# Will this change to a Trainium2 kernel pass its check?

The kernel runs 3 model parts in a row (tinyllama, hgrn, minicpm2) on the 8 cores of one Trainium2 chip. It is written with Tile and Bass and kept as a source tree under src/, which a build step joins into one file. The check builds it, runs it in the instruction-level simulator with the race detector on, and compares the outputs with a reference. The source before the change passes.

## The change

~~~diff
--- a/src/common/stream.py
+++ b/src/common/stream.py
@@ -1,7 +1,7 @@
 from src.common.order import Mark
 class Load:
-    def __init__(self, name, shape, pieces, calm=False):
-        self.name, self.shape, self.pieces, self.calm = name, shape, pieces, calm
+    def __init__(self, name, shape, pieces, calm=False, aside=()):
+        self.name, self.shape, self.pieces, self.calm, self.aside, self.aside_mark = name, shape, pieces, calm, aside, None
         self.after, self.freed, self.mark, self.tile = [], None, None, None
     def bytes(self):
         n = 2
@@ -58,6 +58,13 @@
             else:
                 self.sent += 1
                 x.mark = self._send(x, x.pieces, self.sems[self.sent % self.SEMS])
+    def send_aside(self, engine, *names):
+        for x in (self.loads[n] for n in names):
+            assert not x.after and x.aside_mark is None, x.name
+            sem = self.cx.tc.alloc_semaphore(x.name + "_aside")
+            for part, source in x.aside:
+                engine.dma_start(out=part(x.tile), in_=source).then_inc(sem, 16)
+            x.aside_mark = Mark(sem, 16 * len(x.aside))
     def _send(self, x, pieces, sem):
         sp, count = self.cx.nc.sync, self.counts.get(sem.name, 0)
         if count:
@@ -73,8 +80,8 @@
     def get(self, name):
         self.advance()
         x = self.loads[name]
-        assert x.mark is not None, f"{name} has not been sent for"
-        return x.tile, x.mark
+        assert x.mark is not None and (x.aside_mark or not x.aside), f"{name} has not been sent for"
+        return x.tile, [x.mark, x.aside_mark] if x.aside else x.mark
     def free(self, name, *marks):
         self.loads[name].freed = marks
         self.advance()
--- a/src/schedule.py
+++ b/src/schedule.py
@@ -41,6 +41,7 @@
     run(entries[0])
     t_weights.rotary(cx, t.p, slice(1, 3))
     cx.consts.load_own()
+    cx.stream.send_aside(cx.nc.scalar, "w_gate", "w_up")
     cx.exchange.open()
     t.own.load()
     t_weights.own_columns(cx, t.p)
@@ -73,10 +74,12 @@
     keep_warm(cx, 2, "wo")
     step(attends[1])
     t.own.turn()
-    step(x1s[0], attends[2])
-    run(x1s[0], attends[1], outputs[1])
+    run(x1s[0])
+    step(attends[2])
+    run(attends[1], outputs[1])
     step(attends[2], attends[2])
     run(attends[2], outputs[2])
+    keep_warm(cx, 10, "w_gate")
     t_in.join_columns(cx, t)
     weave(ins[0], x1s[1], pause(3), x1s[2])
     t.vectors.load(t.vectors.cleared)
@@ -101,9 +104,9 @@
     gates, h.x1s = ([f(cx, h, i) for i in three] for f in (h_gates.gates, h_output.finish))
     part = cx.exchange.ends("part")
     weave(gates[0], pause(4), t.ends[2])
+    t_out.send_rows(cx, t)
     h.msg_free, h.flow_free = cx.exchange.ends("y0"), [t.y0[2]]
     weave(gates[1], pause(4), h_output.output(cx, h, 0, 0, *part))
-    t_out.send_rows(cx, t)
     weave(gates[2], pause(2), h.x1s[0])
     run(h_output.output(cx, h, 1, 1, *part))
 def recurrence_feed_forward(cx, h):
--- a/src/tinyllama/ffn_in.py
+++ b/src/tinyllama/ffn_in.py
@@ -12,9 +12,9 @@
     if b == 2 * WHOLE:
         half, _ = cx.stream.get("gu_half")
         return (lambda k: half[:, k, :]), s.half
-    w, here = cx.stream.get(("w_gate", "w_up")[b % 2])
-    c = 128 * (b // 2)
-    return (lambda k: w[:, k, c : c + 128]), here
+    up, c = (b // 4, b % 4) if b < 8 else (b - 8, 4)
+    w, here = cx.stream.get(("w_gate", "w_up")[up])
+    return (lambda k: w[:, k, 128 * c : 128 * c + 128]), here
 def ffn_in(cx, s, i):
     nc, p = cx.nc, s.p
     x, arrived = p.x1all[i], s.x1all[i]
@@ -25,7 +25,7 @@
     marks = {}
     for b in range(2 * WHOLE + 1):
         block, here = _block(cx, s, b)
-        (bank, free), at = ((g, u)[b % 2], b // 2) if b < 8 else (rest, b - 8)
+        (bank, free), at = ((g, u)[b // 4], b % 4) if b < 8 else (rest, b - 8)
         waits = [*free, here, arrived]
         marks[b] = cx.pe.tick(chain(cx, bank.f[:, T * at : T * at + T], [(block(k), x_tiles[k]) for k in range(16)], {0: waits}))
         if b == 4:
--- a/src/tinyllama/weights.py
+++ b/src/tinyllama/weights.py
@@ -8,7 +8,7 @@
     x = [Load(f"x{i}", [128, D], [(lambda t: t[:], ins["x"][T * i : T * i + T, :])]) for i in range(TILES)]
     view = lambda n: ins[n].rearrange("(p j) n -> p (j n)", j=STEP)
     qkv = [Load(n, [128, 16, w], [(lambda t: t[:].rearrange("p j n -> p (j n)"), view(n))]) for n, w in (("w_q", QUERY), ("w_k", KEYS), ("w_v", KEYS))]
-    gu = [Load(n, [128, 16, FF], _rows_of_x1(ins[n])) for n in ("w_gate", "w_up")]
+    gu = [Load(n, [128, 16, FF], *(lambda low, high: (low, False, high))(*_rows_of_x1(ins[n]))) for n in ("w_gate", "w_up")]
     down = ins["w_down"][0 : 128 * WHOLE, :].rearrange("(k p) n -> p k n", p=128)
     wd = [Load(f"wd{j}", [128, 2, D], cut([(lambda t: t[:], down[:, 2 * j : 2 * j + 2, :])], 1), calm=True) for j in range(2)]
     wd.append(Load("wd2", [128, 2, D], [(lambda t: t[:, 0, :], down[:, 4, :]), (lambda t: t[0:HALF, 1, :], ins["w_down"][128 * WHOLE : FF, :])], calm=True))
@@ -23,10 +23,11 @@
         *wd,
     ]
 def _rows_of_x1(w):
-    out = [(lambda t: t[:].rearrange("p (c h) n -> p c h n", h=2)[:, :, 0], w[0:NEXT_D, :].rearrange("(c r) n -> r c n", r=NEXT)[0:128])]
+    out = [], []
     for c in range(8):
+        out[0].append((lambda t, c=c: t[:, 2 * c], w[NEXT * c : NEXT * c + 128, :]))
         for h, row in enumerate((NEXT * c + 128, NEXT_D + REST * c)):
-            out.append((lambda t, c=c, h=h: t[64 * h : 64 * h + 64, 2 * c + 1], w[row : row + REST, :]))
+            out[h].append((lambda t, c=c, h=h: t[64 * h : 64 * h + 64, 2 * c + 1], w[row : row + REST, :]))
     return out
 def gain_pieces(ins):
     return [(0, slice(0, D), ins["g_a"][:])]
~~~

## Review

The diff makes Load carry an aside list, and send_aside issues DMAs on an engine with its own semaphore, whose mark joins the one from the stream. The question for src/common/stream.py: how are tiles allocated, when is x.after empty, how are semaphores shared, and when does a tile get sent?

~~~text
$ cat -n src/common/stream.py | sed -n '1,80p'
1	from src.common.order import Mark
2	class Load:
3	    def __init__(self, name, shape, pieces, calm=False):
4	        self.name, self.shape, self.pieces, self.calm = name, shape, pieces, calm
5	        self.after, self.freed, self.mark, self.tile = [], None, None, None
6	    def bytes(self):
7	        n = 2
8	        for x in self.shape[1:]:
9	            n *= x
10	        return -(-n // 32) * 32
11	class Pad:
12	    def __init__(self, size):
13	        self.size = size
14	class Gate:
15	    def __init__(self, mark):
16	        self.mark = mark
17	class Stream:
18	    SEMS = 14
19	    def __init__(self, cx, loads):
20	        self.cx, self.queue = cx, [x for x in loads if not isinstance(x, Pad)]
21	        self.loads = {x.name: x for x in loads if isinstance(x, Load)}
22	        self.sems = [cx.tc.alloc_semaphore(f"stream{k}") for k in range(self.SEMS)]
23	        self.calm_sems = [cx.tc.alloc_semaphore(f"calm{k}") for k in range(2)]
24	        self.counts, self.sent = {}, 0
25	        size = cx.arena.end["ring"] - cx.arena.start["ring"]
26	        head, live = 0, []
27	        for x in loads:
28	            if isinstance(x, Pad):
29	                head += x.size
30	            if not isinstance(x, Load):
31	                continue
32	            if head + x.bytes() > size:
33	                head = 0
34	            lo, hi = head, head + x.bytes()
35	            x.after = [y for a, b, y in live if a < hi and lo < b]
36	            left = [(a, min(b, lo), y) for a, b, y in live if a < lo] + [(max(a, hi), b, y) for a, b, y in live if b > hi]
37	            live = left + [(lo, hi, x)]
38	            x.tile = cx.arena.tile("ring", x.name, x.shape, at=lo)
39	            head = hi
40	    def advance(self):
41	        cx, nc = self.cx, self.cx.nc
42	        while self.queue and self._may_go(self.queue[0]):
43	            x = self.queue.pop(0)
44	            if isinstance(x, Gate):
45	                cx.hold(nc.sync, x.mark())
46	                continue
47	            if callable(x):
48	                x()
49	                continue
50	            if not x.pieces:
51	                x.mark = [m for y in x.after for m in y.freed]
52	                continue
53	            for y in x.after:
54	                cx.hold(nc.sync, *y.freed)
55	            if x.calm:
56	                for n, piece in enumerate(x.pieces):
57	                    x.mark = [x.mark[-1] if n else None, self._send(x, [piece], self.calm_sems[n % 2])]
58	            else:
59	                self.sent += 1
60	                x.mark = self._send(x, x.pieces, self.sems[self.sent % self.SEMS])
61	    def _send(self, x, pieces, sem):
62	        sp, count = self.cx.nc.sync, self.counts.get(sem.name, 0)
63	        if count:
64	            self.cx.hold(sp, Mark(sem, count))
65	        for part, source in pieces:
66	            source = source(sp) if callable(source) else source
67	            sp.dma_start(out=part(x.tile), in_=source).then_inc(sem, 16)
68	            count += 16
69	        self.counts[sem.name] = count
70	        return Mark(sem, count)
71	    def _may_go(self, x):
72	        return x.mark() is not None if isinstance(x, Gate) else callable(x) or all(y.freed is not None for y in x.after)
73	    def get(self, name):
74	        self.advance()
75	        x = self.loads[name]
76	        assert x.mark is not None, f"{name} has not been sent for"
77	        return x.tile, x.mark
78	    def free(self, name, *marks):
79	        self.loads[name].freed = marks
80	        self.advance()
~~~

Lines 28-39 of src/common/stream.py set x.after from ring offsets, and lines 48-60 send a Load on nc.sync once its predecessors are freed; stream semaphores rotate over 14. The diff also edits src/tinyllama/weights.py. Which loads and pads precede w_gate and w_up, and which rows does each piece fill?

~~~text
$ cat -n src/tinyllama/weights.py | sed -n '1,70p'
1	from concourse import bass
2	from src.common.order import Mark
3	from src.common.rows import cut, plain
4	from src.common.stream import Load, Pad
5	from src.common.types import ALU
6	from src.tinyllama.config import D, FF, HALF, KEYS, NEXT, NEXT_D, OWN, QUERY, REST, STEP, T, TILES, WHOLE
7	def loads(cx, ins):
8	    x = [Load(f"x{i}", [128, D], [(lambda t: t[:], ins["x"][T * i : T * i + T, :])]) for i in range(TILES)]
9	    view = lambda n: ins[n].rearrange("(p j) n -> p (j n)", j=STEP)
10	    qkv = [Load(n, [128, 16, w], [(lambda t: t[:].rearrange("p j n -> p (j n)"), view(n))]) for n, w in (("w_q", QUERY), ("w_k", KEYS), ("w_v", KEYS))]
11	    gu = [Load(n, [128, 16, FF], _rows_of_x1(ins[n])) for n in ("w_gate", "w_up")]
12	    down = ins["w_down"][0 : 128 * WHOLE, :].rearrange("(k p) n -> p k n", p=128)
13	    wd = [Load(f"wd{j}", [128, 2, D], cut([(lambda t: t[:], down[:, 2 * j : 2 * j + 2, :])], 1), calm=True) for j in range(2)]
14	    wd.append(Load("wd2", [128, 2, D], [(lambda t: t[:, 0, :], down[:, 4, :]), (lambda t: t[0:HALF, 1, :], ins["w_down"][128 * WHOLE : FF, :])], calm=True))
15	    return [
16	        x[0],
17	        *qkv,
18	        *x[1:],
19	        Load("wo", [128, 2, D], plain(ins["w_o"])),
20	        Pad(5632),
21	        *gu,
22	        Load("gu_half", [128, 16, 2 * HALF], []),
23	        *wd,
24	    ]
25	def _rows_of_x1(w):
26	    out = [(lambda t: t[:].rearrange("p (c h) n -> p c h n", h=2)[:, :, 0], w[0:NEXT_D, :].rearrange("(c r) n -> r c n", r=NEXT)[0:128])]
27	    for c in range(8):
28	        for h, row in enumerate((NEXT * c + 128, NEXT_D + REST * c)):
29	            out.append((lambda t, c=c, h=h: t[64 * h : 64 * h + 64, 2 * c + 1], w[row : row + REST, :]))
30	    return out
31	def gain_pieces(ins):
32	    return [(0, slice(0, D), ins["g_a"][:])]
33	def own_pieces(cx, ins):
34	    g = ins["g_m"]
35	    return [
36	        (0, slice(0, 128), lambda e: g[bass.ds(cx.pid(e) * NEXT, 128)]),
37	        (1, slice(0, 64), lambda e: g[bass.ds(cx.pid(e) * NEXT + 128, 64)]),
38	        (1, slice(64, 128), lambda e: g[bass.ds(cx.pid(e) * REST + NEXT_D, 64)]),
39	    ]
40	def own_columns(cx, p):
41	    pool, sem = cx.nc.gpsimd, cx.tc.alloc_semaphore("xown_in")
42	    x, pid = cx.inputs("tinyllama")["x"].rearrange("(i p) n -> p i n", p=T), cx.pid(cx.nc.gpsimd)
43	    pool.dma_start(out=p.xown[:, :, 0:NEXT], in_=x[:, :, bass.ds(pid * NEXT, NEXT)]).then_inc(sem, 16)
44	    pool.dma_start(out=p.xown[:, :, NEXT:OWN], in_=x[:, :, bass.ds(pid * REST + NEXT_D, REST)]).then_inc(sem, 16)
45	    p.xown_in = Mark(sem, 32)
46	def rotary(cx, p, tiles):
47	    ins, sem = cx.inputs("tinyllama"), cx.tc.alloc_semaphore(f"rotary{tiles.start}_in")
48	    for j, n in enumerate(("cos", "sin")):
49	        src = ins[n].rearrange("(i p) e -> p i e", p=128)[:, tiles]
50	        cx.nc.scalar.dma_start(out=p.cs[:, tiles, j, :], in_=src).then_inc(sem, 16)
51	    p.cs_in[tiles.start] = Mark(sem, 32)
52	def shape_rotary(cx, p, tiles):
53	    dve = cx.nc.vector
54	    cx.hold(dve, p.cs_in[tiles.start])
55	    for h in range(2):
56	        half = slice(32 * h, 32 * h + 32)
57	        cx.dve.tick(dve.tensor_copy(p.cos[:, tiles, half], p.cs[:, tiles, 0, :]))
58	        end = cx.dve.tick(dve.tensor_scalar(p.sin[:, tiles, half], p.cs[:, tiles, 1, :], (-1.0, 1.0)[h], None, ALU.mult))
59	    p.ready.update({i: end for i in range(tiles.start, tiles.stop)})
~~~

src/schedule.py moves the order of steps and sends the aside early. The question: what stands before the new send_aside?

~~~text
$ cat -n src/schedule.py | sed -n '1,80p'
1	from src.common.context import Context
2	from src.common.order import at_gap, pause, run, step, weave
3	from src.common.pipes import warm
4	from src.hgrn import ffn_in as h_in, ffn_out as h_out, gates as h_gates, output as h_output, weights as h_weights
5	from src.minicpm2 import cache as m_cache, entry as m_entry, ffn as m_ffn, output as m_output, project as m_project
6	from src.minicpm2 import scores as m_scores, values as m_values, warm as m_warm, weights as m_weights
7	from src.states import states
8	from src.tinyllama import attend as t_attend, entry as t_entry, ffn_in as t_in, ffn_out as t_out, output as t_output
9	from src.tinyllama import project as t_project, weights as t_weights
10	def build(tc, ins, outs):
11	    cx = Context(tc, ins, outs)
12	    with cx.stack:
13	        t, h, m = states(cx)
14	        with cx.critical("prompt"):
15	            prompt(cx, t, h, m)
16	        with cx.critical("recurrence"):
17	            recurrence(cx, t, h)
18	            recurrence_feed_forward(cx, h)
19	            arrived(cx, t.p.mixed, t.rows)
20	        store(cx, outs[0], t.p.mixed)
21	        tc.no_sync_barrier()
22	        with cx.critical("decode_attention"):
23	            decode_attention(cx, h, m)
24	        with cx.critical("decode_hidden"):
25	            decode_hidden(cx, h, m)
26	        store(cx, outs[1], h.p.parts)
27	        tc.no_sync_barrier()
28	        with cx.critical("decode_last"):
29	            m_ffn.ffn_out(cx, m)
30	            cx.exchange.finish()
31	            arrived(cx, [m.p.y2all], [m.y2all])
32	        cx.nc.sync.dma_start(out=outs[2][:, :], in_=flat(m.p.y2all))
33	def prompt(cx, t, h, m):
34	    three = range(3)
35	    projects, attends, outputs, x1s, ins, outs, t.ends = ([f(cx, t, i) for i in three] for f in (t_project.project, t_attend.attend, t_output.output, t_output.finish, t_in.ffn_in, t_out.ffn_out, t_out.finish))
36	    entries = [t_entry.entry(cx, t, i) for i in three]
37	    cx.stream.advance()
38	    t.vectors.clear()
39	    cx.consts.identity(t.gains.load, lambda: t_weights.rotary(cx, t.p, slice(0, 1)), cx.consts.load_mask)
40	    t.gains.turn()
41	    run(entries[0])
42	    t_weights.rotary(cx, t.p, slice(1, 3))
43	    cx.consts.load_own()
44	    cx.exchange.open()
45	    t.own.load()
46	    t_weights.own_columns(cx, t.p)
47	    x, here = cx.stream.get("x0")
48	    warm(cx, 8, x[:, 0:512], here)
49	    cx.stream.free("x0", *t.x_read[0], cx.pe.now())
50	    t_weights.shape_rotary(cx, t.p, slice(0, 1))
51	    step(projects[0], projects[0])
52	    cx.consts.shape_mask()
53	    keep_warm(cx, 9)
54	    run(projects[0])
55	    keep_warm(cx, 3)
56	    step(attends[0], entries[1], entries[1], attends[0])
57	    t_weights.shape_rotary(cx, t.p, slice(1, 3))
58	    keep_warm(cx, 2)
59	    step(projects[1], attends[0])
60	    run(entries[1])
61	    cx.stream.free("x1", *t.x_read[1])
62	    step(projects[1])
63	    run(attends[0])
64	    step(entries[2])
65	    keep_warm(cx, 3)
66	    run(outputs[0], projects[1])
67	    step(entries[2], projects[2], attends[1])
68	    run(entries[2])
69	    cx.stream.free("x2", *t.x_read[2])
70	    step(projects[2], attends[1])
71	    keep_warm(cx, 7, "wo")
72	    run(projects[2])
73	    keep_warm(cx, 2, "wo")
74	    step(attends[1])
75	    t.own.turn()
76	    step(x1s[0], attends[2])
77	    run(x1s[0], attends[1], outputs[1])
78	    step(attends[2], attends[2])
79	    run(attends[2], outputs[2])
80	    t_in.join_columns(cx, t)
~~~

Lines 15-30 of src/tinyllama/weights.py show the ring order and that half h=1 fills partitions 64-127 of odd blocks; lines 72-80 of src/schedule.py show the old step order. What follows in the schedule up to the moved send_rows and the definition of keep_warm?

~~~text
$ cat -n src/schedule.py | sed -n '80,159p'
80	    t_in.join_columns(cx, t)
81	    weave(ins[0], x1s[1], pause(3), x1s[2])
82	    t.vectors.load(t.vectors.cleared)
83	    h_weights.bias(cx, h.p)
84	    m_weights.rotary(cx, m.p)
85	    run(ins[1])
86	    t.vectors.turn()
87	    h_weights.forget_bias(cx, h)
88	    m_weights.shape_rotary(cx, m.p)
89	    run(ins[2])
90	    run(outs[0])
91	    run(outs[1])
92	    weave(outs[2], pause(1), t.ends[0])
93	    run(t.ends[1])
94	def keep_warm(cx, count, name="w_q"):
95	    w, here = cx.stream.get(name)
96	    warm(cx, count, w[:].rearrange("p k n -> p (k n)")[:, 0:512], here)
97	def recurrence(cx, t, h):
98	    three = range(3)
99	    h.glu_done, h.trail_free = t.glu_done, [t.down[2]]
100	    h_gates.join_columns(cx, h)
101	    gates, h.x1s = ([f(cx, h, i) for i in three] for f in (h_gates.gates, h_output.finish))
102	    part = cx.exchange.ends("part")
103	    weave(gates[0], pause(4), t.ends[2])
104	    h.msg_free, h.flow_free = cx.exchange.ends("y0"), [t.y0[2]]
105	    weave(gates[1], pause(4), h_output.output(cx, h, 0, 0, *part))
106	    t_out.send_rows(cx, t)
107	    weave(gates[2], pause(2), h.x1s[0])
108	    run(h_output.output(cx, h, 1, 1, *part))
109	def recurrence_feed_forward(cx, h):
110	    ins = [h_in.ffn_in(cx, h, i) for i in range(3)]
111	    out = lambda i, slot, *before: h_out.ffn_out(cx, h, i, slot, *cx.exchange.ends(*before))
112	    weave(ins[0], h_output.output(cx, h, 2, 0, *cx.exchange.ends("s0")), pause(4), h.x1s[1])
113	    run(out(0, 1, "s1"))
114	    weave(ins[1], pause(5), h.x1s[2])
115	    run(out(1, 0, "s2"))
116	    h_out.finish(cx, h, 0)
117	    run(ins[2])
118	    weave(out(2, 1, "half0"), pause(2), at_gap(h_out.finish, cx, h, 1))
119	    cx.stream.free("h_wd", cx.pe.now())
120	def decode_attention(cx, h, m):
121	    keys = m_cache.turn_keys(cx, m)
122	    for _ in range(5):
123	        step(keys)
124	    h_out.finish(cx, h, 2)
125	    m.y1, m.early_free, m.hidden_free = h.y1[2], [h.x1[2]], cx.pe.now()
126	    m_entry.entry(cx, m)
127	    m_project.clear_queries(cx, m)
128	    run(keys)
129	    m_warm.warm_up(cx, m, 16)
130	    h_out.send_rows(cx, h, (0, 1))
131	    m_project.project(cx, m)
132	    m_warm.warm_up(cx, m, 4)
133	    m_scores.scores(cx, m)
134	    m_warm.warm_up(cx, m, 10)
135	    m_values.values(cx, m)
136	    m_warm.warm_up(cx, m, 16)
137	    m_output.output(cx, m)
138	    m_warm.warm_up(cx, m, 14)
139	def decode_hidden(cx, h, m):
140	    h_out.send_rows(cx, h, (2,), m.mixall, m.x1all)
141	    m_ffn.ffn_in(cx, m)
142	    m_warm.warm_up(cx, m, 12)
143	    arrived(cx, h.p.parts, [*h.rows, m.hall])
144	def arrived(cx, tiles, marks):
145	    sp = cx.nc.sync
146	    cx.hold(sp, *marks)
147	    sp.clobber_nop([sp.lower_ap(t[:]) for t in tiles])
148	def flat(tile):
149	    return tile[:].rearrange("p c n -> p (c n)")
150	def store(cx, out, tiles):
151	    for i, t in enumerate(tiles):
152	        cx.nc.sync.dma_start(out=out[128 * i : 128 * i + 128, :], in_=flat(t))
~~~

The same lines of src/schedule.py leave open how the changed block order meets banks and column joins, so the diff's src/tinyllama/ffn_in.py comes next. Which readers wait on which marks[b], and who consumes the w_gate and w_up marks there?

~~~text
$ cat -n src/tinyllama/ffn_in.py | sed -n '1,75p'
1	from src.common.glu import glu_columns
2	from src.common.norm import gathered_root, row
3	from src.common.pipes import chain
4	from src.tinyllama.config import D, FF, HALF, T, WHOLE
5	def join_columns(cx, s):
6	    half, room = cx.stream.get("gu_half")
7	    for j, n in enumerate(("w_gate", "w_up")):
8	        w, here = cx.stream.get(n)
9	        cx.hold_pool(here, *room)
10	        s.half = cx.pool.tick(cx.nc.gpsimd.tensor_copy(half[:, :, HALF * j : HALF * j + HALF], w[:, :, 128 * WHOLE : FF]))
11	def _block(cx, s, b):
12	    if b == 2 * WHOLE:
13	        half, _ = cx.stream.get("gu_half")
14	        return (lambda k: half[:, k, :]), s.half
15	    w, here = cx.stream.get(("w_gate", "w_up")[b % 2])
16	    c = 128 * (b // 2)
17	    return (lambda k: w[:, k, c : c + 128]), here
18	def ffn_in(cx, s, i):
19	    nc, p = cx.nc, s.p
20	    x, arrived = p.x1all[i], s.x1all[i]
21	    cols = p.cols[:, 9 + 3 * (i % 2) : 12 + 3 * (i % 2)]
22	    r = gathered_root(cx, cols, x[:], 8, D, 128, arrived)
23	    x_tiles = [x[:, k // 2, T * (k % 2) : T * (k % 2) + T] for k in range(16)]
24	    g, u, rest = (cx.arena.wide.take() for _ in range(3))
25	    marks = {}
26	    for b in range(2 * WHOLE + 1):
27	        block, here = _block(cx, s, b)
28	        (bank, free), at = ((g, u)[b % 2], b // 2) if b < 8 else (rest, b - 8)
29	        waits = [*free, here, arrived]
30	        marks[b] = cx.pe.tick(chain(cx, bank.f[:, T * at : T * at + T], [(block(k), x_tiles[k]) for k in range(16)], {0: waits}))
31	        if b == 4:
32	            line = row(cx, p.row[i][:], cols[:, 2:3], r)
33	        if b == 7:
34	            blocks = lambda v: v.rearrange("p (b t) -> p b t", t=T)
35	            read, s.glu_done = glu_columns(cx, p.glu, blocks(p.hid[i][:, 0:512]), blocks(g[0].f), blocks(u[0].f), p.row[i][:], 4, 128, marks[7], line, s.glu_done)
36	            cx.arena.wide.give(g[0], read)
37	            cx.arena.wide.give(u[0], read)
38	        if b < 2 * WHOLE:
39	            yield
40	    if i == 2:
41	        for load in ("w_gate", "w_up", "gu_half"):
42	            cx.stream.free(load, marks[2 * WHOLE])
43	    f, hid, one = rest[0].f, p.hid[i], lambda v: v.unsqueeze(1)
44	    glu_columns(cx, p.glu, one(hid[:, 512:640]), one(f[:, 0:128]), one(f[:, 128:256]), p.row[i][:], 1, 128, marks[10], line, s.glu_done)
45	    read, s.glu_done = glu_columns(cx, p.glu, one(hid[0:64, 640:768]), one(f[0:64, 256:384]), one(f[64:128, 256:384]), p.row[i][:], 1, 64, cx.dve.now())
46	    cx.arena.wide.give(rest[0], read)
47	    s.hid[i] = s.glu_done
~~~

The first line of src/common/stream.py imports Mark from src.common.order, and the diff now returns a list from get for w_gate and w_up. The question: does a hold accept nested lists of marks, and how do step, run, weave and pause move the generators that the diff reorders?

~~~text
$ cat -n src/common/order.py | sed -n '1,80p'
1	from collections import namedtuple
2	Mark = namedtuple("Mark", "sem value section", defaults=(None,))
3	class Progress:
4	    def __init__(self, cx, name):
5	        self.cx, self.sem, self.count = cx, cx.tc.alloc_semaphore(name), 0
6	    def tick(self, inst):
7	        inst.then_inc(self.sem, 1)
8	        self.count += 1
9	        return self.now()
10	    def now(self):
11	        return Mark(self.sem, self.count, self.cx.section) if self.count else None
12	class Holds:
13	    def __init__(self, cx):
14	        self.cx, self.passed = cx, {}
15	    def __call__(self, engine, *marks):
16	        for m in marks:
17	            if isinstance(m, list):
18	                self(engine, *m)
19	                continue
20	            if m is None or m.section not in (None, self.cx.section):
21	                continue
22	            key = engine.engine, m.sem.name, m.section
23	            if self.passed.get(key, 0) < m.value:
24	                engine.wait_ge(m.sem, m.value)
25	                self.passed[key] = m.value
26	def run(*stages):
27	    for s in stages:
28	        for _ in s:
29	            pass
30	def step(*stages):
31	    for s in stages:
32	        next(s, None)
33	def pause(gaps):
34	    for _ in range(gaps):
35	        yield
36	def at_gap(stage, *args):
37	    stage(*args)
38	    yield
39	def weave(main, *others):
40	    left = list(others)
41	    for _ in main:
42	        while left:
43	            if next(left[0], left) is left:
44	                left.pop(0)
45	                continue
46	            break
47	    run(*left)
~~~

Lines 17-25 of src/common/order.py unfold nested lists and wait on marks without a section, so the two-part mark survives a hold; ffn_in lines 26-46 keep each column with its bank. Line 106 of src/schedule.py moves send_rows; imported t_out is ffn_out: what does send_rows read, write and wait on?

~~~text
$ cat -n src/tinyllama/ffn_out.py | sed -n '1,80p'
1	from src.common.norm import squares
2	from src.common.pipes import turn_out
3	from src.common.reduce import add_parts, groups_of, send_partial
4	from src.common.types import ALU, F32
5	from src.tinyllama.config import HALF, NEXT, NEXT_D, REST, T, WHOLE
6	def ffn_out(cx, s, i):
7	    p = s.p
8	    w = [cx.stream.get(f"wd{j}") for j in range(3)]
9	    hid = [p.hid[i][:, T * k : T * k + T] for k in range(WHOLE)] + [p.hid[i][0:HALF, T * WHOLE : T * WHOLE + T]]
10	    rows = [w[k // 2][0][:, k % 2, :] for k in range(WHOLE)] + [w[2][0][0:HALF, 1, :]]
11	    here = [mark for _, mark in w]
12	    slot = (2, 0, 1)[i]
13	    s.parts[i] = yield from send_partial(cx, f"part{i}", p.stage[slot], p.parts[i], groups_of(NEXT, REST), hid, rows, *here, s.hid[i], s.attended[2], *cx.exchange.ends("mix"))
14	    s.down[i] = cx.pe.now()
15	    if i == 2:
16	        for j in range(3):
17	            cx.stream.free(f"wd{j}", s.down[i])
18	def finish(cx, s, i):
19	    nc, p = cx.nc, s.p
20	    bank, m = add_parts(cx, p.parts[i], slice(0, T), s.parts[i])
21	    y = p.y0[i]
22	    cx.hold(nc.vector, m, s.x1[i])
23	    s.y0[i] = end = cx.dve.tick(nc.vector.tensor_tensor(y[:], bank.f[:, 0:256], p.x1[:, i, :], ALU.add))
24	    cx.arena.wide.give(bank, end)
25	    yield
26	    out = turn_out(cx, y, 256, p.y0m[i], s.vectors.col("h_g_a", 2), end, s.vectors.ready)
27	    stat = squares(cx, p.junk[:, 0:NEXT], y[:, 0:NEXT], p.y0m[i][:].bitcast(F32)[:, 128:129], end)
28	    s.y0T[i] = cx.exchange.gather(f"y0t{i}", s.next.y0T[i][:], p.y0m[i][:], out, stat)
29	def send_rows(cx, s):
30	    pairs = []
31	    for y, every in zip(s.p.y0, s.p.mixed):
32	        rows = every[:].rearrange("p c n -> p (c n)")
33	        pairs += [(rows[:, 0:NEXT_D], y[:, 0:NEXT]), (rows[:, NEXT_D:], y[:, NEXT:])]
34	    s.rows = [cx.exchange.to_first("rows", pairs, *s.y0.values())]
~~~

Lines 25-39 of src/common/stream.py place loads between arena.start and arena.end of the ring, with src/tinyllama/weights.py line 20 skipping 5632 bytes. The question: how large is the ring?

~~~text
$ grep -rnE '^(D|FF|HALF|KEYS|NEXT|QUERY|T|WHOLE|REST|NEXT_D|OWN|STEP|TILES)\b.*=|"ring"|def (warm|take|give|tile|chain|hold_pool|critical)\b|Pad\(|Gate\(|alloc_semaphore|Stream\(|\.scalar\b|at="|wide' src
src/states.py:15:    t.gains = Vectors(cx, "gains", range(16), t_weights.gain_pieces(ti), cx.nc.scalar, step=16, area="parts", at=0)
src/states.py:17:    cx.stream = Stream(cx, order_of_loads(cx, t, h, ti, hi, mi))
src/states.py:32:    gate = lambda marks, i: Gate(lambda: marks.get(i))
src/states.py:33:    sent = lambda name: Gate(lambda: next(iter(cx.exchange.ends(name)), None))
src/minicpm2/config.py:2:D, OWN, HALF = 1536, 192, 64
src/minicpm2/config.py:7:FF, FF_BLOCKS, FF_ROWS = 480, 4, 120
src/minicpm2/output.py:9:    bank, free = cx.arena.wide.take()
src/minicpm2/output.py:15:    cx.arena.wide.give(bank, s.x1)
src/minicpm2/values.py:18:    out, free = cx.arena.wide.take()
src/minicpm2/values.py:33:    cx.arena.wide.give(out, end)
src/minicpm2/project.py:16:    bank, free = cx.arena.wide.take()
src/minicpm2/project.py:20:    cx.hold(nc.scalar, read)
src/minicpm2/project.py:21:    s.v = cx.act.tick(nc.scalar.activation(p.v[:], bank.f[0:N, (GROUPS + 1) * E : QKV], ACT.Copy, scale=scale))
src/minicpm2/project.py:22:    cx.arena.wide.give(bank, s.v)
src/minicpm2/weights.py:25:    sem = cx.tc.alloc_semaphore("minicpm2_rotary")
src/minicpm2/ffn.py:16:        bank, free = cx.arena.wide.take()
src/minicpm2/ffn.py:23:        cx.arena.wide.give(b, read, end)
src/minicpm2/ffn.py:25:    cx.hold(nc.scalar, m)
src/minicpm2/ffn.py:26:    end = cx.act.tick(nc.scalar.activation(p.hT[:], bank.h[0:FF_ROWS, 0 : FF_BLOCKS * N], ACT.Copy))
src/minicpm2/ffn.py:32:    bank, free = cx.arena.wide.take()
src/minicpm2/ffn.py:38:    cx.arena.wide.give(bank, end)
src/minicpm2/cache.py:16:            cx.hold(nc.scalar, m)
src/minicpm2/cache.py:17:            s.keys[i] = cx.act.tick(nc.scalar.activation(keys_of(k, i), bank.h[:, 0:PAST], ACT.Copy))
src/minicpm2/scores.py:13:        bank, free = cx.arena.wide.take()
src/minicpm2/scores.py:28:    cx.hold(nc.scalar, top)
src/minicpm2/scores.py:31:        end = cx.act.tick(nc.scalar.activation(p.p[:, lo : lo + width], bank.f[0:ROWS, 0:width], ACT.Exp, bias=nm[:, 2:3], accum_out=sm[:, part : part + 1]))
src/minicpm2/scores.py:32:        cx.arena.wide.give(bank, end)
src/minicpm2/entry.py:8:    (rows, free_rows), (cols, free_cols) = cx.arena.wide.take(), cx.arena.small.take()
src/minicpm2/entry.py:16:    cx.hold(nc.scalar, m, clear)
src/minicpm2/entry.py:17:    cx.act.tick(nc.scalar.activation(p.xm[0][:, 0:N], cols.f[:, 0:N], ACT.Copy, scale=gains[:, 0:1]))
src/minicpm2/entry.py:18:    end = cx.act.tick(nc.scalar.activation(p.xm[0][0:HALF, N : 2 * N], cols.f[0:HALF, N : 2 * N], ACT.Copy, scale=gains[0:HALF, 1:2]))
src/minicpm2/entry.py:22:    cx.arena.wide.give(rows, s.res)
src/common/norm.py:3:    cx.hold(cx.nc.scalar, cx.squared, *after)
src/common/norm.py:4:    cx.squared = cx.act.tick(cx.nc.scalar.activation(junk, x, ACT.Square, accum_out=out))
src/common/norm.py:24:    cx.hold(nc.scalar, m)
src/common/norm.py:25:    end = cx.act.tick(nc.scalar.activation(out, bank.f[:, 0:128], ACT.Copy))
src/common/reduce.py:10:        bank, free = cx.arena.wide.take()
src/common/reduce.py:21:            cx.hold(nc.scalar, m, *after)
src/common/reduce.py:22:            end = cx.act.tick(nc.scalar.activation(part(stage), src, ACT.Copy))
src/common/reduce.py:23:        cx.arena.wide.give(bank, end)
(126 lines in all)
~~~

Lines 29-34 of src/tinyllama/ffn_out.py pass on the y0 marks and send through the exchange under the name rows; the last search found 126 lines in all, was cut short and left the ring's size open. What do the definitions in src/common show for the exchange's to_first, ends, the arena's bounds, and warm?

~~~text
$ grep -rnE 'def (warm|take|give|tile|chain|to_first|ends|gather|open|finish|scatter|_.*)\(|"ring"|self\.(sems?|last|sent|names|marks|slots|done|order|count|started|queue|room|free) =|remote|rearm|ring|wait_ge|sem_clear' src/common
src/common/arena.py:4:    "ring": 121600,
src/common/arena.py:13:    def __init__(self, arena, tensor):
src/common/arena.py:15:    def __getitem__(self, key):
src/common/arena.py:22:    def __init__(self, banks):
src/common/arena.py:24:    def take(self):
src/common/arena.py:26:    def give(self, bank, *marks):
src/common/arena.py:29:    def __init__(self, nc, stack):
src/common/arena.py:40:    def tile(self, area, name, shape, dtype=BF16, at=None):
src/common/arena.py:49:def _product(xs):
src/common/stream.py:3:    def __init__(self, name, shape, pieces, calm=False):
src/common/stream.py:12:    def __init__(self, size):
src/common/stream.py:15:    def __init__(self, mark):
src/common/stream.py:19:    def __init__(self, cx, loads):
src/common/stream.py:20:        self.cx, self.queue = cx, [x for x in loads if not isinstance(x, Pad)]
src/common/stream.py:22:        self.sems = [cx.tc.alloc_semaphore(f"stream{k}") for k in range(self.SEMS)]
src/common/stream.py:24:        self.counts, self.sent = {}, 0
src/common/stream.py:25:        size = cx.arena.end["ring"] - cx.arena.start["ring"]
src/common/stream.py:38:            x.tile = cx.arena.tile("ring", x.name, x.shape, at=lo)
src/common/stream.py:61:    def _send(self, x, pieces, sem):
src/common/stream.py:71:    def _may_go(self, x):
src/common/order.py:4:    def __init__(self, cx, name):
src/common/order.py:5:        self.cx, self.sem, self.count = cx, cx.tc.alloc_semaphore(name), 0
src/common/order.py:13:    def __init__(self, cx):
src/common/order.py:15:    def __call__(self, engine, *marks):
src/common/order.py:24:                engine.wait_ge(m.sem, m.value)
src/common/consts.py:6:    def __init__(self, cx):
src/common/vectors.py:4:    def __init__(self, cx, name, names, pieces, engine, step=1, area="const", at=None):
src/common/pipes.py:2:def warm(cx, count, rhs, *after):
src/common/pipes.py:8:def chain(cx, out, pairs, waits=None):
src/common/exchange.py:9:    def __init__(self, cx):
src/common/exchange.py:10:        self.cx, self.sent = cx, []
src/common/exchange.py:11:    def gather(self, name, every, mine, *after):
src/common/exchange.py:13:    def scatter(self, name, every, mine, *after):
src/common/exchange.py:15:    def _send(self, name, every, mine, after, **pattern):
src/common/exchange.py:19:        pool.remote_dma_broadcast_einops(every.bitcast(I32), mine.bitcast(I32), remote_sem=arrived, local_sem=done, **pattern)
src/common/exchange.py:20:        end = Mark(done, pool.remote_dma_broadcast_local_sem_inc)
src/common/exchange.py:23:    def to_first(self, name, tiles, *after):
src/common/exchange.py:33:                pool.remote_dma(every[:, lo : lo + n], own, remote_sem=arrived, local_sem=done, pid=mine.peer_pid, routing_id=mine.peer_routing_id, dma_engine_mask=mask)
src/common/exchange.py:38:    def open(self):
src/common/exchange.py:42:    def ends(self, *kinds):
(43 lines in all)
~~~

src/common/arena.py line 4 gives the ring 121600 bytes, and src/common/exchange.py lines 23-42 define to_first, open and ends. The question from the moved send_rows: what does to_first hold on, which queue does it fill, and does ends(name) depend on the order of sends?

~~~text
$ cat -n src/common/exchange.py | sed -n '1,70p'
1	from functools import reduce
2	from operator import and_
3	from concourse.replica_groups import get_cc_xor_peer_info
4	from src.common.order import Mark
5	from src.common.types import F32, I32
6	NODE = 128
7	class Exchange:
8	    ARRIVALS = 16
9	    def __init__(self, cx):
10	        self.cx, self.sent = cx, []
11	    def gather(self, name, every, mine, *after):
12	        return self._send(name, every, mine, after, repeat="R p f -> S p R f")
13	    def scatter(self, name, every, mine, *after):
14	        return self._send(name, every, mine, after, rearrange="R p (S f) -> S p R f")
15	    def _send(self, name, every, mine, after, **pattern):
16	        cx, pool = self.cx, self.cx.nc.gpsimd
17	        arrived, done = (cx.tc.alloc_semaphore(f"{name}_{end}") for end in ("in", "out"))
18	        cx.hold(pool, *after)
19	        pool.remote_dma_broadcast_einops(every.bitcast(I32), mine.bitcast(I32), remote_sem=arrived, local_sem=done, **pattern)
20	        end = Mark(done, pool.remote_dma_broadcast_local_sem_inc)
21	        self.sent.append((name, end))
22	        return Mark(arrived, self.ARRIVALS)
23	    def to_first(self, name, tiles, *after):
24	        cx, pool = self.cx, self.cx.nc.gpsimd
25	        arrived, done = (cx.tc.alloc_semaphore(f"{name}_{end}") for end in ("in", "out"))
26	        cx.hold(pool, *after)
27	        for arm in pool.switch_core_id(n=NODE):
28	            routes = [get_cc_xor_peer_info(arm.logical - arm.logical % 8 + r, r) for r in range(8)]
29	            mask = reduce(and_, (x.peer_dma_mask for x in routes))
30	            each, mine = len(tiles) * mask.bit_count(), routes[arm.logical % 8]
31	            for every, own in tiles:
32	                lo, n = arm.logical % 8 * own.shape[1], own.shape[1]
33	                pool.remote_dma(every[:, lo : lo + n], own, remote_sem=arrived, local_sem=done, pid=mine.peer_pid, routing_id=mine.peer_routing_id, dma_engine_mask=mask)
34	            if arm.logical % 8:
35	                pool.sem_inc(arrived, 8 * each)
36	        self.sent.append((name, Mark(done, each)))
37	        return Mark(arrived, 8 * each)
38	    def open(self):
39	        cx, t = self.cx, self.cx.consts.minus_half
40	        every = cx.arena.tile("const", "hello", [128, 8, 1], F32)
41	        self.opened = self.gather("hello", every[:], t[:], cx.consts.half_ready)
42	    def ends(self, *kinds):
43	        return [end for name, end in self.sent if name.startswith(kinds)]
44	    def finish(self):
45	        self.cx.hold(self.cx.nc.gpsimd, self.opened, *self.ends(""))
~~~

src/common/exchange.py lines 23-37 pass the y0 marks to a hold on gpsimd and then write into the first core's mixed tiles, so an earlier send may meet an earlier tenant; lines 42-43 choose by name. Where is mixed placed and who else shares its area?

~~~text
$ grep -rnE 'mixed|hold_pool|def warm|arena\.warm|def hold|self\.hold|"(parts|stage|early|late|x|cache|flow|big|work|attend|low|high|mix)"|late=|overlay|area ?=|\bareas?\b' src
src/states.py:13:    t.vectors = h.vectors = m.vectors = Vectors(cx, "late", names, pieces, cx.nc.gpsimd)
src/states.py:15:    t.gains = Vectors(cx, "gains", range(16), t_weights.gain_pieces(ti), cx.nc.scalar, step=16, area="parts", at=0)
src/states.py:16:    t.mixed, t.x1all, t.y0T, h.mixed, h.x1all, h.parts = {}, {}, {}, {}, {}, {}
src/minicpm2/warm.py:3:def warm_up(cx, s, count):
src/minicpm2/project.py:33:    cx.hold_pool(s.hidden_free)
src/minicpm2/plan.py:14:    arena.reuse("early", 13312)
src/minicpm2/plan.py:15:    p.xm = [tile("early", f"xm3_{i}", [128, 50]) for i in range(2)]
src/minicpm2/plan.py:16:    p.res = tile("early", "res3", [N, OWN], F32)
src/minicpm2/plan.py:17:    p.x1 = tile("early", "x1_3", [N, OWN], F32)
src/minicpm2/plan.py:18:    p.xb = tile("early", "xb3", [N, OWN])
src/minicpm2/plan.py:19:    p.mix = tile("early", "mix3", [64, GROUPS, PAIRS, 2])
src/minicpm2/plan.py:20:    p.hT = tile("early", "hT3", [120, 4 * N])
src/minicpm2/plan.py:21:    p.y2 = tile("early", "y2", [N, OWN])
src/minicpm2/plan.py:22:    arena.reuse("work", 6144)
src/minicpm2/plan.py:23:    p.first, p.second = (tile("work", n, [N, GROUPS + 1, 64], F32) for n in ("first3", "second3"))
src/minicpm2/plan.py:24:    p.rot = tile("work", "rot3", [N, GROUPS + 1, 2, 64])
src/minicpm2/plan.py:25:    p.v = tile("work", "v3new", [N, 64])
src/minicpm2/plan.py:26:    p.k = tile("work", "k3new", [128, PAIRS])
src/minicpm2/plan.py:27:    p.q = tile("work", "q3", [128, PAIRS * 78])
src/minicpm2/plan.py:28:    p.p = tile("work", "prob3", [ROWS, 641])
src/minicpm2/plan.py:29:    p.new = tile("work", "new3", [ROWS, N])
src/minicpm2/plan.py:30:    p.pT = tile("work", "pT3", [128, 6, ROWS])
src/minicpm2/plan.py:31:    p.silu = tile("work", "silu3", [N, FF], F32)
src/minicpm2/plan.py:32:    p.hid = tile("work", "hid3", [N, FF])
src/minicpm2/entry.py:14:        cx.hold_pool(*s.early_free)
src/schedule.py:19:            arrived(cx, t.p.mixed, t.rows)
src/schedule.py:20:        store(cx, outs[0], t.p.mixed)
src/common/norm.py:10:    cx.hold_pool(m, cx.consts.ready)
src/common/arena.py:5:    "early": 20128,
src/common/arena.py:6:    "flow": 10368,
src/common/arena.py:7:    "mix": 12288,
src/common/arena.py:9:    "parts": 12288,
src/common/arena.py:10:    "work": 16512,
src/common/arena.py:40:    def tile(self, area, name, shape, dtype=BF16, at=None):
src/common/arena.py:42:        offset = self.used[area] if at is None else self.start[area] + at
src/common/arena.py:43:        assert offset + size <= self.end[area], f"{name}: {size} bytes at {offset - self.start[area]} of area {area}"
src/common/arena.py:45:            self.used[area] = -(-(offset + size) // 32) * 32
src/common/arena.py:47:    def reuse(self, area, at=0):
src/common/arena.py:48:        self.used[area] = self.start[area] + at
src/common/vectors.py:4:    def __init__(self, cx, name, names, pieces, engine, step=1, area="const", at=None):
(98 lines in all)
~~~

The last lines show separate areas in src/common/arena.py, with early and work reused; the cut listing did not show mixed's own area or the bodies of hold_pool and warm. From t.p.mixed and t.p.y0 in the diff's send_rows: which areas hold them, where are areas reused, and who else names mixed?

~~~text
$ grep -rnE 'p\.mixed|mixed\[|p\.y0\b|\.reuse\(|tile\("(mix|parts)"|f?"mixed|f?"y0|def hold_pool|hold_pool =|def warm\(|ends\("(s0|y0|mix|rows)|\(p\.(mixed|attn|att|mix)\b' src
src/minicpm2/values.py:32:        end = cx.dve.tick(nc.vector.tensor_copy(p.mix[:, :, :, c], half))
src/minicpm2/plan.py:14:    arena.reuse("early", 13312)
src/minicpm2/plan.py:22:    arena.reuse("work", 6144)
src/schedule.py:19:            arrived(cx, t.p.mixed, t.rows)
src/schedule.py:20:        store(cx, outs[0], t.p.mixed)
src/schedule.py:104:    h.msg_free, h.flow_free = cx.exchange.ends("y0"), [t.y0[2]]
src/schedule.py:112:    weave(ins[0], h_output.output(cx, h, 2, 0, *cx.exchange.ends("s0")), pause(4), h.x1s[1])
src/common/pipes.py:2:def warm(cx, count, rhs, *after):
src/common/context.py:30:    def hold_pool(self, *marks):
src/tinyllama/ffn_out.py:13:    s.parts[i] = yield from send_partial(cx, f"part{i}", p.stage[slot], p.parts[i], groups_of(NEXT, REST), hid, rows, *here, s.hid[i], s.attended[2], *cx.exchange.ends("mix"))
src/tinyllama/ffn_out.py:21:    y = p.y0[i]
src/tinyllama/ffn_out.py:28:    s.y0T[i] = cx.exchange.gather(f"y0t{i}", s.next.y0T[i][:], p.y0m[i][:], out, stat)
src/tinyllama/ffn_out.py:31:    for y, every in zip(s.p.y0, s.p.mixed):
src/tinyllama/output.py:10:    s.mixed[i] = yield from send_partial(cx, f"mix{i}", p.stage[i % 2], p.mixed[i], groups_of(NEXT, REST), lhs, [w[:, k, :] for k in range(2)], here, s.mixT[i], *cx.exchange.ends(f"mix{i - 2}"))
src/tinyllama/output.py:15:    bank, m = add_parts(cx, p.mixed[i], slice(0, T), s.mixed[i])
src/tinyllama/plan.py:16:    cx.arena.reuse("early", 1024)
src/tinyllama/plan.py:19:    cx.arena.reuse("early", 13312)
src/tinyllama/plan.py:21:    p.y0m = [tile("early", f"y0m{i}", [128, 258]) for i in three]
src/tinyllama/plan.py:25:    p.y0 = [tile("flow", f"y0_{i}", [128, 256]) for i in three]
src/tinyllama/plan.py:28:    p.mixed = [tile("mix", f"mixed{i}", [128, 8, 256]) for i in three]
src/tinyllama/plan.py:30:    p.parts = [tile("parts", f"parts{i}", [128, 8, 256]) for i in three]
src/hgrn/output.py:10:    s.mixed[i] = yield from send_partial(cx, f"s{i}", p.stage[slot], p.mixed[i], groups_of(OWN), lhs, [w[:, 0, :], w[0:HALF, 1, :]], here, *s.s[i], *free)
src/hgrn/output.py:16:    res = cx.pool.tick(nc.gpsimd.tensor_tensor(p.res[:, i, :], p.y0[i][:, 0:OWN], p.b_o[:], ALU.add))
src/hgrn/output.py:21:    bank, m = add_parts(cx, p.mixed[i], slice(0, T), s.mixed[i])
src/hgrn/plan.py:8:    p.y0T = [tile("entry", f"y0T{i}", [128, 8, 258], at=4128 * i) for i in three]
src/hgrn/plan.py:9:    p.mixed = [tile("parts", f"mixed2_{i}", [128, 8, 192], at=4096 * i) for i in three]
src/hgrn/plan.py:11:    p.parts = [tile("parts", f"parts2_{i}", [128, 8, 192], at=4096 * i) for i in three]
src/hgrn/plan.py:16:    arena.reuse("early", 13312)
src/hgrn/plan.py:20:    arena.reuse("early", 17920)
src/hgrn/plan.py:22:    arena.reuse("flow")
~~~

The last lines put t.p.mixed in area mix and y0 in flow, with hgrn reusing flow and parts; the bodies of hold_pool and warm and the flow tenants were not shown. The remaining question for the check: does the earlier x1s[0] run or the split weight load break any access?

## Verdict

1. w_gate and w_up: the piece for partitions 64-127 of odd blocks moves from nc.sync to the scalar queue. The remaining pieces fill even blocks and partitions 0-63, so no bytes are written twice.
2. Before, w_gate and w_up each had one stream mark of its own. Now get returns two marks for w_gate and w_up; the aside semaphore is separate and its value is the total of its DMAs. src/common/order.py lines 15-21 unfold lists and accept marks without a section. ffn_in.py lines 8-9 and 29 pass the list on. The bodies of chain, warm and hold_pool were not read; calm loads already give nested marks, so they likely pass lists on.
3. send_aside asserts an empty x.after. The ring has 121600 bytes (arena.py line 4); widths were not read, so an empty x.after is likely, not proved.
4. ffn_in: g takes w_gate blocks 0-3, u takes w_up blocks 0-3, rest takes 8, 9 and 10. Both banks are read after marks[7], the last of the eight chains.
5. send_rows: it passes all y0 marks (ffn_out.py line 34) to a hold, which skips those of another section (order.py line 20), and t.ends[2] has run at schedule.py line 103. ends("y0") selects by name. mixed lies in mix, while hgrn uses parts. Reading y0 earlier likely only helps.
6. The heaviest open risk is x1s[0] finishing before a step of attends[2]: their buffers and their banks were not read. mix0 was sent at line 66, so a deadlock is unlikely. Likely outcome: passes.

Forecast: passes.

## The check

~~~text
tile_stack_tinyllama_hgrn_minicpm2.py: 46 modules, 1621 lines
Relative error of output 0 in the simulator: 4.345e-03
Relative error of output 1 in the simulator: 6.047e-03
Relative error of output 2 in the simulator: 5.979e-03
1 passed
~~~

## What the pass rests on

The check passed, so the x1s[0] order and the list marks held; src/schedule.py lines 42-46 load the own vectors after the place of send_aside. Which engine does src/states.py give those vectors, so that a later load on the scalar queue could order the aside pieces without their mark?

~~~text
$ cat -n src/states.py | sed -n '8,45p'
8	def states(cx):
9	    t, h, m = SimpleNamespace(), SimpleNamespace(), SimpleNamespace()
10	    ti, hi, mi = cx.inputs("tinyllama"), cx.inputs("hgrn"), cx.inputs("minicpm2")
11	    cx.consts = Consts(cx)
12	    names, pieces = own_rows(h_weights.vectors(hi) + m_weights.vectors(mi))
13	    t.vectors = h.vectors = m.vectors = Vectors(cx, "late", names, pieces, cx.nc.gpsimd)
14	    t.own = Vectors(cx, "own_g", ["g", "g+"], t_weights.own_pieces(cx, ti), cx.nc.gpsimd)
15	    t.gains = Vectors(cx, "gains", range(16), t_weights.gain_pieces(ti), cx.nc.scalar, step=16, area="parts", at=0)
16	    t.mixed, t.x1all, t.y0T, h.mixed, h.x1all, h.parts = {}, {}, {}, {}, {}, {}
17	    cx.stream = Stream(cx, order_of_loads(cx, t, h, ti, hi, mi))
18	    t.p = t_plan.plan(cx)
19	    h.p = h_plan.plan(cx, t.p)
20	    m.p = m_plan.plan(cx, h.p)
21	    for s, names in (
22	        (t, "x_read r hT projected turned v qkT p_read pT_read attended mixT x1 x1_turned hid parts down y0 rows"),
23	        (h, "prepared s x1 x1_turned hid y1"),
24	    ):
25	        for n in names.split():
26	            setattr(s, n, {})
27	    t.glu_done, t.next = None, h.p
28	    h.y0T, h.y0, h.trailed, h.done, h.gate_free = t.y0T, t.y0, [None, None], [None, None], [None, None]
29	    m.keys, h.rows = {}, []
30	    return t, h, m
31	def order_of_loads(cx, t, h, ti, hi, mi):
32	    gate = lambda marks, i: Gate(lambda: marks.get(i))
33	    sent = lambda name: Gate(lambda: next(iter(cx.exchange.ends(name)), None))
34	    first, down = (lambda v: (v[:-3], v[-3:]))(t_weights.loads(cx, ti))
35	    hgrn, minicpm2 = h_weights.loads(hi), m_weights.loads(mi)
36	    return [*first[:-2], sent("mix0"), *first[-2:], gate(t.x1all, 1), *down, *hgrn[:-1], gate(h.x1all, 0), hgrn[-1], *minicpm2]
~~~

The lookup of the vectors' engine in src/states.py goes with the body of warm and chain in src/common/pipes.py, whose location the earlier search printed. Does warm pass each mark to a hold on the PE before its first matmul?

~~~text
$ cat -n src/common/pipes.py | sed -n '1,35p'
1	from src.common.types import ACT
2	def warm(cx, count, rhs, *after):
3	    bank, free = cx.arena.wide.take()
4	    cx.hold(cx.nc.tensor, *free, *after)
5	    for _ in range(count):
6	        inst = cx.nc.tensor.matmul(bank.f[:, 0 : rhs.shape[-1]], cx.consts.eye[:], rhs, start=True, stop=True)
7	    cx.arena.wide.give(bank, cx.pe.tick(inst))
8	def chain(cx, out, pairs, waits=None):
9	    pe, last = cx.nc.tensor, len(pairs) - 1
10	    for k, (lhsT, rhs) in enumerate(pairs):
11	        if waits and k in waits:
12	            cx.hold(pe, *waits[k])
13	        inst = pe.matmul(out, lhsT, rhs, start=k == 0, stop=k == last)
14	    return inst
15	def blocks_in_turn(cx, blocks, tiles, cut, waits, then):
16	    pe = cx.nc.tensor
17	    for last, ks in ((False, range(cut)), (True, range(cut, len(tiles)))):
18	        cx.hold(pe, *(then if last else ()))
19	        for (out, first, w), hold in zip(blocks, waits):
20	            cx.hold(pe, *(() if last else hold))
21	            for k in ks:
22	                inst = pe.matmul(out, w(k), tiles[k], start=first and k == 0, stop=k == len(tiles) - 1, skip_group_check=True)
23	            yield cx.pe.tick(inst) if last else None
24	def turn(cx, blocks, *after):
25	    pe, bank = cx.nc.tensor, cx.arena.small.take()
26	    bank, free = bank
27	    cx.hold(pe, *free, cx.consts.ready, *after)
28	    for out, in_ in blocks:
29	        k = in_.shape[0]
30	        lo = in_.base_partition()
31	        inst = pe.transpose(out(bank.h), in_, cx.consts.eye[lo : lo + k, lo : lo + k])
32	    return bank, cx.pe.tick(inst)
33	def turn_out(cx, x, width, out, gains, *after):
34	    nc, n = cx.nc, x.shape[0]
35	    widths = [min(128, width - 128 * b) for b in range(-(-width // 128))]
~~~

The risk rests on how the race detector orders a DMA write against an engine's read. The question for docs: does a page say that DMAs of one queue are ordered by the queue alone, or that only a semaphore wait orders them for a reader?

~~~text
$ grep -rnE '[Rr]ace ?([Cc]ondition|detector)|same queue|FIFO|in order' docs
(library or docs, not printed)
~~~

Lines 2-4 and 8-12 of src/common/pipes.py hold all marks on the tensor engine before the matmuls, the vectors own load is on gpsimd, and the DMA page (docs/trainium-docs/engines/05-dma-engines.md) says that, inside one queue of one SDMA engine, a later descriptor's completion proves an earlier one's reads but not its writes. What does the detector report when get hands out just the stream's mark?

The aside mark returned by get is the wait that guards partitions 64-127 of the odd blocks of w_gate and w_up, written from the scalar queue on a semaphore of their own. The stream's mark counts just the sync pieces. Without the aside mark, join_columns on gpsimd and the ffn_in chains on the tensor engine read those bytes with nothing that orders them after the scalar DMAs. The data has likely landed by then, so the race detector should report a data race, a RaceCondition, and not a bad value.

~~~diff
--- a/src/common/stream.py
+++ b/src/common/stream.py
@@ -81,7 +81,7 @@
         self.advance()
         x = self.loads[name]
         assert x.mark is not None and (x.aside_mark or not x.aside), f"{name} has not been sent for"
-        return x.tile, [x.mark, x.aside_mark] if x.aside else x.mark
+        return x.tile, x.mark
     def free(self, name, *marks):
         self.loads[name].freed = marks
         self.advance()
~~~

The build should succeed and the simulation should end with a data race: RaceCondition between a scalar-queue DMA write of w_gate or w_up, and a read by the gpsimd tensor_copy of join_columns or by a tensor engine matmul of ffn_in.

~~~text
tile_stack_tinyllama_hgrn_minicpm2.py: 46 modules, 1621 lines
E   concourse.bass_interp.WorkerRaceCondition: Worker process crashed during simulation: 1 (exit code 1), 2 (exit code 1), 3 (exit code 1), 4 (exit code 1), 5 (exit code 1), 6 (exit code 1), 7 (exit code 1), 8 (exit code 1)
E   Worker 1 raised bass_rust.RaceCondition: Single-core race (core 0)
E   READ(timed_kernel/w_gate_115) without proper synchronization with prior op WRITE(timed_kernel/w_gate_115) that updates w_gate_aside to 16, but this READ only waited on w_gate_aside >= 0. The prior op is SDMA packets on HWDGE queue of Activation (qActDynamicHW) engines 0,1,2,3,4,5,6,7,8,9,10,11,12,13,14,15 (#8 on engine 0).
E   Prior Instruction I-344 : ACT DMACopy out=[dt.bfloat16@timed_kernel/w_gate_115_set+721600:[[11264, 64], [1, 704]]] in=[dt.bfloat16@tinyllama_w_gate_set+1081344:[[704, 64], [1, 704]]] queue=qActDynamicHW mode=Copy oob_is_err=True cce_op=AluOpType.bypass single_packet=False ant_dge_precooked=False  update:S[w_gate_aside]+=16 layer=timed_kernel
E   Current Instruction I-1045 :  PL TensorCopy wait:S[stream8]>=256 out=[dt.bfloat16@timed_kernel/gu_half_117_set:[[2048, 128], [128, 16], [1, 64]]] in=[dt.bfloat16@timed_kernel/w_gate_115_set+640:[[11264, 128], [704, 16], [1, 64]]]  update:S[pool]++1 layer=timed_kernel
E   Prior WRITE AP: PhysicalAccessPattern(ap=[[11264, 64], [1, 704]], offset=721600, dtype=dt.bfloat16, dynamic_ap_info=None, memref='timed_kernel/w_gate_115', memsetref='timed_kernel/w_gate_115_set', shape_register=None, bass_ap=None)
E   Current READ AP: PhysicalAccessPattern(ap=[[11264, 128], [704, 16], [1, 64]], offset=640, dtype=dt.bfloat16, dynamic_ap_info=None, memref='timed_kernel/w_gate_115', memsetref='timed_kernel/w_gate_115_set', shape_register=None, bass_ap=None)
E   Shadow view of prior WRITE:134
E   Shadow view of current READ:614
E   Prior Instruction Traceback:
E     File "test_sim_stack_tinyllama_hgrn_minicpm2.py", line 1161, in test_tile_stack_tinyllama_hgrn_minicpm2
E       _rtest()
E     File "test_sim_stack_tinyllama_hgrn_minicpm2.py", line 867, in test_tile_stack_tinyllama_hgrn_minicpm2
E       _ret = tile_stack_tinyllama_hgrn_minicpm2_kernel(tc, ins, outs)
E     File "src/main.py:6, in tile_stack_tinyllama_hgrn_minicpm2_kernel
E       schedule__build(tc, ins, outs)
E     File "src/schedule.py:15, in schedule__build
E       schedule__prompt(cx, t, h, m)
E     File "src/schedule.py:44, in schedule__prompt
E       cx.stream.send_aside(cx.nc.scalar, "w_gate", "w_up")
E     File "src/common/stream.py:66, in send_aside
E       engine.dma_start(out=part(x.tile), in_=source).then_inc(sem, 16)
E   Current Instruction Traceback:
E     File "test_sim_stack_tinyllama_hgrn_minicpm2.py", line 1161, in test_tile_stack_tinyllama_hgrn_minicpm2
E       _rtest()
E     File "test_sim_stack_tinyllama_hgrn_minicpm2.py", line 867, in test_tile_stack_tinyllama_hgrn_minicpm2
E       _ret = tile_stack_tinyllama_hgrn_minicpm2_kernel(tc, ins, outs)
E     File "src/main.py:6, in tile_stack_tinyllama_hgrn_minicpm2_kernel
E       schedule__build(tc, ins, outs)
E     File "src/schedule.py:15, in schedule__build
E       schedule__prompt(cx, t, h, m)
E     File "src/schedule.py:83, in schedule__prompt
E       tinyllama_ffn_in__join_columns(cx, t)
E     File "src/tinyllama/ffn_in.py:10, in tinyllama_ffn_in__join_columns
E       s.half = cx.pool.tick(cx.nc.gpsimd.tensor_copy(half[:, :, tinyllama_config__HALF * j : tinyllama_config__HALF * j + tinyllama_config__HALF], w[:, :, 128 * tinyllama_config__WHOLE : tinyllama_config__FF]))
E   caused by RuntimeError: in instruction I-1045: OpDebugInfo(OpDebugInfoData { op_name: None, tensorizer_id: None, filename: Some("tile_stack_tinyllama_hgrn_minicpm2.py"), lineno: Some(1309), bass_funcname: Some("tinyllama_ffn_in__join_columns"), kernel_name: Some("test_tile_stack_tinyllama_hgrn_minicpm2:timed_kernel"), 
E   (The other workers' errors are in this exception's `raised`, and on stderr.)
1 failed
~~~

## Why

In the changed kernel, send_aside in src/common/stream.py writes partitions 64-127 of the odd blocks of w_gate and w_up from the scalar queue, on one semaphore per tile. The other pieces go through nc.sync on a stream semaphore. Stream.get returns both marks, and Holds unfolds the list into waits. With the aside mark taken out of get, the gpsimd tensor_copy of join_columns waited for stream8 >= 256 but only for w_gate_aside >= 0, and worker 1 raised RaceCondition. The runs do not isolate the ffn_in reads, the new block order, the earlier send_rows or the earlier x1s[0]; the whole passed.

In these runs, join_columns held when its marks for w_gate covered all the tile's pieces, on one semaphore or two, and raced when one semaphore's mark was missing.

Read before the verdict: src/common/stream.py:1-80, src/tinyllama/weights.py:1-70, src/schedule.py:1-80, src/schedule.py:80-159, src/tinyllama/ffn_in.py:1-75, src/common/order.py:1-80, src/tinyllama/ffn_out.py:1-80, src/common/exchange.py:1-70.
